# Will this change to a Trainium2 kernel pass its check?

The kernel runs 3 model parts in a row (gemma270, modernb, openelm) on the 8 cores of one Trainium2 chip. It is written with Tile and Bass and kept as a source tree under src/, which a build step joins into one file. The check builds it, runs it in the instruction-level simulator with the race detector on, and compares the outputs with a reference. The source before the change passes.

## The change

~~~diff
--- a/src/gemma/order.py
+++ b/src/gemma/order.py
@@ -86,7 +86,7 @@
     if l == 0:
         k.stream.send(2, window=NARROW)
         send(k, 1, a)
-        k.stream.send(1, behind=[a.ks], last=2)
+        k.stream.send(1, behind=[a.ks], last=1)
     else:
         k.stream.send(5, last=1)
 def gated(k, l, a, b, w):
--- a/src/modernb/config.py
+++ b/src/modernb/config.py
@@ -14,5 +14,6 @@
 MIX, OUT, MEAN, SUMS = 0, 5, 6, 4
 IDLE = 3
 GATE = (0, 1, 2, 3)
-DOWN, ROWS = 7, (5, 6)
+DOWN = 7, 5
+SIDE = D // 2
 
--- a/src/modernb/mlp.py
+++ b/src/modernb/mlp.py
@@ -1,7 +1,7 @@
 from concourse import mybir
-from src.common.arena import spread, wide
+from src.common.arena import wide
 from src.common.order import Section
-from src.modernb.config import CH, DOWN, EACH, GATE, HT, OWN, ROWS
+from src.modernb.config import CH, DOWN, EACH, GATE, HT, OWN, SIDE
 ACT = mybir.ActivationFunctionType
 ALU = mybir.AluOpType
 def gate(k, w):
@@ -28,12 +28,22 @@
             made.append(s.dve(nc.vector.tensor_tensor(pl.hid[:, 3 * i : 3 * i + 3, :], gel[:], wide(own[1], [3, OWN]), ALU.mult)))
         nc.scalar.preload_act_table_set("natural_log_exp_and_others")
         s.ends(pe=[w.gate, w.up, pl.h2, *banks], act=[banks[0], banks[2], *pl.gel], dve=[banks[1], banks[3], *pl.gel, pl.hid])
+def halves(k):
+    return [[wide(k.arena.bank[i], [SIDE // 2])[OWN * g : OWN * g + OWN] for i in DOWN] for g in range(2)]
+def seed(k):
+    nc, pl, y = k.nc, k.m, halves(k)
+    each = 128 // 4
+    for half in range(2):
+        for ch in range(CH):
+            for g in range(2):
+                at = each * (2 * g + half)
+                nc.tensor.matmul(y[g][half][:, ch::CH], pl.xb[:, ch, :], k.c.eye[:, at : at + each], start=ch == 0, stop=False)
 def down(k, w):
-    nc, pl = k.nc, k.m
-    y = wide(k.arena.bank[DOWN], [CH, OWN])
-    for m in range(CH):
+    nc, pl, y = k.nc, k.m, halves(k)
+    for half, copy in enumerate((nc.vector.tensor_copy, nc.scalar.copy)):
         for i in range(HT):
-            nc.tensor.matmul(y[:, m, :], w.down[:, i, m::CH], pl.hid[:, i, :], start=i == 0, stop=i == HT - 1)
-    nc.vector.tensor_tensor(pl.y[:], pl.x[:], y, ALU.add)
-    spread(k, pl.rows[:], pl.y[:], ROWS)
+            for g in range(2):
+                at = SIDE * g + SIDE // 2 * half
+                nc.tensor.matmul(y[g][half], pl.hid[:, i, :], w.down[:, i, at : at + SIDE // 2], start=False, stop=i == HT - 1)
+        copy(pl.rows[:, SIDE // 2 * half : SIDE // 2 * (half + 1)], wide(k.arena.bank[DOWN[half]], [SIDE // 2]))
 
--- a/src/modernb/out.py
+++ b/src/modernb/out.py
@@ -3,6 +3,7 @@
 from src.common.arena import wide
 from src.common.order import Section
 from src.common.pulse import beat
+from src.modernb import mlp
 from src.modernb.config import CH, D, EPS, IDLE, MEAN, OUT, OWN, PAIRS, SUMS
 ALU = mybir.AluOpType
 def project(k, w):
@@ -17,8 +18,9 @@
         s.wait(nc.vector, s.pe(mm))
         s.wait(nc.tensor, s.dve(nc.vector.tensor_tensor(pl.xb[:], pl.x[:], y, ALU.add)))
         added = s.dve(nc.vector.tensor_tensor(pl.x[:], pl.x[:], y, ALU.add))
+        mlp.seed(k)
         s.wait(nc.vector, added, norms.sums(k, s, total, pl.xb))
-        beat(k, IDLE, 3, 4)
+        beat(k, IDLE, 1, 4)
         mean = total.unsqueeze(1).broadcast_to(every)
         centered = s.dve(nc.vector.scalar_tensor_tensor(pl.c[:], mean, -1.0 / D, pl.x[:], ALU.mult, ALU.add))
         rooted = norms.root(k, s, pl.rs[:], squared, c.eps(D, EPS), norms.squares(k, s, squared, pl.c[:], pl.sq[:], [centered]))
--- a/src/modernb/plan.py
+++ b/src/modernb/plan.py
@@ -1,7 +1,7 @@
 from src.common.arena import BF16, F32, P
 from src.common.gains import Gains
 from src.common.stream import blocks, grouped, groups, packed, together
-from src.modernb.config import ALL, CH, D, EACH, HALO, HT, OWN, PAIRS, RUNS
+from src.modernb.config import ALL, CH, D, EACH, HALO, HT, OWN, PAIRS, RUNS, SIDE
 class Plan:
     def __init__(self, k):
         k.arena.shelf["work"].reopen()
@@ -35,8 +35,7 @@
         self.h2 = work("m_h2", [P, CH, OWN])
         self.gel = [work(f"m_gel{i}", [P, 3, OWN]) for i in range(2)]
         self.hid = work("m_hid", [P, HT, OWN])
-        self.y = work("m_y", [P, CH, OWN])
-        self.rows = work("m_rows", [OWN, D])
+        self.rows = work("m_rows", [2 * OWN, SIDE])
         self.y1 = k.nc.dram_tensor("y1_all", [8, OWN, D], BF16)
 class Weights:
     def __init__(self, k):
--- a/src/openelm/order.py
+++ b/src/openelm/order.py
@@ -2,11 +2,13 @@
 from concourse import mybir
 from src.common.flow import Flow
 from src.gemma.config import GROUPS
+from src.modernb.config import SIDE
 from src.openelm import attn, cache, mlp, out, qkv
 from src.openelm.config import ALL, CORES, THIRDS, WIDE
+SIDES = [(64 * i, slice(SIDE * i, SIDE * i + SIDE)) for i in range(2)]
 def layer(k):
     nc, pl, w = k.nc, k.e, k.ew
-    k.x.scatter("last", (pl.last[:], k.m.rows[40:, :], "R (S b) f -> S (b R) f", {"b": 3}))
+    k.x.scatter("last", *((pl.last[:, cols], k.m.rows[at + 40 : at + 64, :], "R (S b) f -> S (b R) f", {"b": 3}) for at, cols in SIDES))
     k.stream.send(behind=[k.m.rows])
     with Flow(k, "e") as flow:
         for i in range(9):
@@ -45,7 +47,7 @@
 def outputs(k, rank):
     y0 = k.g.y0[:, :].rearrange("(i r q) d -> r i q d", r=8, q=2)[rank]
     own = [(y0[t.g.first // 2 : (t.g.first + t.n) // 2], t.out[:]) for t in k.g.tok.values()]
-    return [*own, (k.m.y1[rank, :, :], k.m.rows[:])]
+    return [*own, *((k.m.y1[rank, :, cols], k.m.rows[at : at + 64, :]) for at, cols in SIDES)]
 def parts(pl, rank):
     if rank == 0:
         return []
~~~

## Review

The hunk in src/modernb/out.py places mlp.seed before the norm and cuts a beat from 3 to 1. In which banks do y, total, squared and the beat lie, and which waits stand before the seed's matmuls?

~~~text
$ cat -n src/modernb/out.py | sed -n '1,50p'
1	from concourse import mybir
2	from src.common import norms
3	from src.common.arena import wide
4	from src.common.order import Section
5	from src.common.pulse import beat
6	from src.modernb.config import CH, D, EPS, IDLE, MEAN, OUT, OWN, PAIRS, SUMS
7	ALU = mybir.AluOpType
8	def project(k, w):
9	    nc, pl, c = k.nc, k.m, k.c
10	    by, bm, bs = (k.arena.bank[i] for i in (OUT, MEAN, SUMS))
11	    with Section(k, "m_out") as s:
12	        y, total, squared, every = wide(by, [CH, OWN]), wide(bm, [OWN]), wide(bs, [OWN]), [128, CH, OWN]
13	        for m in range(CH):
14	            for i in range(PAIRS):
15	                mm = nc.tensor.matmul(y[:, m, :], w.o[:, i, m::CH], pl.mix[:, i, :], start=i == 0, stop=i == PAIRS - 1)
16	        beat(k, IDLE, 2, 4)
17	        s.wait(nc.vector, s.pe(mm))
18	        s.wait(nc.tensor, s.dve(nc.vector.tensor_tensor(pl.xb[:], pl.x[:], y, ALU.add)))
19	        added = s.dve(nc.vector.tensor_tensor(pl.x[:], pl.x[:], y, ALU.add))
20	        s.wait(nc.vector, added, norms.sums(k, s, total, pl.xb))
21	        beat(k, IDLE, 3, 4)
22	        mean = total.unsqueeze(1).broadcast_to(every)
23	        centered = s.dve(nc.vector.scalar_tensor_tensor(pl.c[:], mean, -1.0 / D, pl.x[:], ALU.mult, ALU.add))
24	        rooted = norms.root(k, s, pl.rs[:], squared, c.eps(D, EPS), norms.squares(k, s, squared, pl.c[:], pl.sq[:], [centered]))
25	        s.wait(nc.vector, centered)
26	        gained = s.dve(nc.vector.tensor_tensor(pl.cg[:], pl.c[:], pl.norm2[0].unsqueeze(2).broadcast_to(every), ALU.mult))
27	        beat(k, IDLE, 4, 4)
28	        s.wait(nc.vector, gained, rooted)
29	        s.dve(nc.vector.tensor_tensor(pl.h2[:], pl.cg[:], pl.rs[:].unsqueeze(1).broadcast_to(every), ALU.mult))
30	        s.ends(
31	            pe=[w.o, pl.mix, pl.xb, pl.sq, c.ones, by, bm, bs],
32	            dve=[pl.x, pl.xb, pl.c, pl.cg, pl.rs, pl.h2, pl.norm2.cols, by, bm],
33	            act=[pl.c, pl.sq, pl.rs, c.epsilon, bs],
34	        )
~~~

Lines 10-19 showed y in bank OUT, two vector reads of it, and a tensor wait naming the first read alone; OUT is 5 in the config hunk and DOWN now holds 5. The same hunk gives the others: total lies in bank 6 (MEAN), squared in 4 (SUMS) and the beat in 3 (IDLE). Where is Section from line 4 defined?

~~~text
$ grep -rnE 'class Section|Section\(|mlp\.(seed|down|gate)|out\.project|last=|def (send|wide|beat|sums|squares|scatter)\b' src
src/modernb/norm.py:9:    with Section(k, f"m_stats{n}") as s:
src/modernb/norm.py:28:    with Section(k, "m_residual") as s:
src/modernb/mlp.py:10:    with Section(k, "m_gate") as s:
src/modernb/order.py:45:        out.project(k, w)
src/modernb/order.py:46:        mlp.gate(k, w)
src/modernb/order.py:47:        mlp.down(k, w)
src/modernb/attn.py:11:    with Section(k, "m_score") as s:
src/modernb/attn.py:43:    with Section(k, "m_clear") as s:
src/modernb/attn.py:48:    with Section(k, "m_mix") as s:
src/modernb/enter.py:10:    with Section(k, "m_small", alone=True) as s:
src/modernb/enter.py:20:    with Section(k, "m_mask") as s:
src/modernb/qkv.py:47:    with Section(k, f"m_values{tile}") as s:
src/modernb/out.py:11:    with Section(k, "m_out") as s:
src/gemma/proj.py:14:    with Section(k, name) as s:
src/gemma/norm.py:10:    with Section(k, "root") as s:
src/gemma/query.py:30:    with Section(k, f"g{l}_roots_{t.g.name}") as s:
src/gemma/kv.py:19:    with Section(k, "kv") as s:
src/gemma/order.py:89:        k.stream.send(1, behind=[a.ks], last=2)
src/gemma/order.py:91:        k.stream.send(5, last=1)
src/gemma/order.py:139:def send(k, l, t):
src/gemma/attn.py:14:    with Section(k, f"g{l}_score{b}") as s:
src/gemma/load.py:8:    with Section(k, f"g_rows_{t.g.name}", alone=True) as s:
src/gemma/load.py:12:    with Section(k, f"g_turns_{t.g.name}", alone=True) as s:
src/gemma/load.py:21:    with Section(k, f"g_small_{which[0].raw.name}", alone=True) as s:
src/gemma/load.py:26:    with Section(k, "g_key_places", alone=True) as s:
src/gemma/load.py:31:    with Section(k, "g_row_places", alone=True) as s:
src/gemma/load.py:37:    with Section(k, "g_mask") as s:
src/gemma/load.py:43:    with Section(k, f"g_enter_{t.g.name}") as s:
src/gemma/load.py:52:    with Section(k, f"g_angles_{t.g.name}") as s:
src/common/arena.py:52:def wide(bank, dims, at=0):
src/common/gains.py:28:    with Section(k, "gains") as s:
src/common/stream.py:47:    def send(self, most=None, after=(), behind=(), last=None, window=WINDOW):
src/common/order.py:10:class Section:
src/common/consts.py:19:    with Section(k, "consts") as s:
src/common/pulse.py:5:def beat(k, bank, count, width=1, behind=None):
src/common/pulse.py:7:    with Section(k, "pulse") as s:
src/common/exchange.py:13:    def scatter(self, slot, *sends):
src/common/norms.py:10:def squares(k, s, total, x, sq, ready):
src/common/norms.py:16:def sums(k, s, total, x):
src/openelm/mlp.py:21:    with Section(k, "e_gate") as s:
(58 lines in all)
~~~

The grep placed Section at src/common/order.py:10, the callers at src/modernb/order.py:45-47 and the sender at src/common/stream.py:47. Hazards so far: the seed's write to bank 5 against the second vector read, bank 7's owner, and the queue order. Does Section order anything beyond the explicit waits?

~~~text
$ cat -n src/common/order.py | sed -n '1,80p'
1	LANES = ("pe", "act", "dve", "pool", "load")
2	SETS = 2
3	class Lanes:
4	    def __init__(self, tc):
5	        self.sets = [{lane: tc.alloc_semaphore(f"s{i}_{lane}") for lane in LANES} for i in range(SETS)]
6	        self.turn = 0
7	    def next(self):
8	        self.turn += 1
9	        return self.sets[self.turn % SETS]
10	class Section:
11	    def __init__(self, k, name, alone=False):
12	        self.k, self.name, self.alone = k, name, alone
13	        self.count, self.seen, self.table = dict.fromkeys(LANES, 0), {}, {}
14	    def __enter__(self):
15	        if self.k.flow:
16	            return self
17	        self.sems = {"load": self.k.tc.alloc_semaphore(self.name)} if self.alone else self.k.lanes.next()
18	        self.guard = self.k.tc.tile_critical(name=self.name, done=self.table)
19	        self.guard.__enter__()
20	        return self
21	    def __exit__(self, *error):
22	        return None if self.k.flow else self.guard.__exit__(*error)
23	    def mark(self, lane, inst, by=1):
24	        if self.k.flow:
25	            assert lane != "load", "no loads in a flow"
26	            return lane, 0
27	        inst.then_inc(self.sems[lane], by)
28	        self.count[lane] += by
29	        return lane, self.count[lane]
30	    def pe(self, inst):
31	        return self.mark("pe", inst)
32	    def act(self, inst):
33	        return self.mark("act", inst)
34	    def dve(self, inst):
35	        return self.mark("dve", inst)
36	    def pool(self, inst):
37	        return self.mark("pool", inst)
38	    def load(self, inst):
39	        return self.mark("load", inst, 16)
40	    def wait(self, engine, *points):
41	        for lane, n in points:
42	            if self.seen.get((id(engine), lane), 0) < n:
43	                self.seen[id(engine), lane] = n
44	                engine.wait_ge(self.sems[lane], n)
45	    def done(self, point, *tensors):
46	        if self.k.flow:
47	            return
48	        lane, n = point
49	        listed = {t[:].tensor.name: t[:] for t in tensors}
50	        self.table.setdefault((self.sems[lane], n), []).extend(listed.values())
51	    def ends(self, **lanes):
52	        if self.k.flow:
53	            return
54	        for lane in LANES:
55	            if self.count[lane]:
56	                self.done((lane, self.count[lane]), *lanes.pop(lane, ()))
57	        assert not lanes, f"{self.name}: no marks on {list(lanes)}"
~~~

The first grep named src/modernb/order.py:45-47 as where project, gate and down follow each other. What stands between them and in the lines around?

~~~text
$ cat -n src/modernb/order.py | sed -n '1,60p'
1	from src import ahead
2	from src.common.flow import Flow
3	from src.common.pulse import beat
4	from src.common.stream import NARROW
5	from src.gemma import rows
6	from src.gemma.config import GROUPS
7	from src.modernb import attn, enter, mlp, norm, out, qkv
8	from src.modernb.config import HALO, OWN
9	def layer(k):
10	    w = k.mw
11	    a, b = (k.g.tok[g] for g in GROUPS)
12	    enter.receive(k)
13	    with Flow(k, "m_ahead"):
14	        ahead.constants(k)
15	        for tokens, banks in ((a, (5, 6)), (b, (2, 3))):
16	            rows.turn(k, tokens, banks)
17	        attn.clear(k)
18	        beat(k, 3, 2, 4)
19	    k.stream.send(behind=[k.m.hand])
20	    with Flow(k, "m") as flow:
21	        flow.settle(("act", "dve"), k.m.own, k.m.halo)
22	        flow.settle(("pe",), k.m.own, k.m.halo, w.v, w.o, w.gate, w.up, w.down)
23	        beat(k, 3, 6, 4, k.m.halo[:, :128])
24	        for n in (HALO, OWN):
25	            norm.stats(k, n)
26	        for n in (HALO, OWN):
27	            norm.center(k, n)
28	        norm.turn(k, HALO)
29	        beat(k, 3, 2, 4)
30	        norm.turn(k, OWN)
31	        norm.residual(k)
32	        beat(k, 3, 2, 4)
33	        keyed, asked = qkv.keys(k, w), qkv.queries(k, w)
34	        next(keyed), next(asked), next(keyed), next(asked)
35	        qkv.values(k, w, 0)
36	        attn.score(k)
37	        for i in range(3):
38	            attn.soft(k, i)
39	        qkv.values(k, w, 1)
40	        for step in (attn.scale, attn.turn):
41	            for i in range(3):
42	                step(k, i)
43	        attn.mix(k)
44	        beat(k, 3, 1, 4)
45	        out.project(k, w)
46	        mlp.gate(k, w)
47	        mlp.down(k, w)
48	        flow.witness()
49	    k.stream.free(w.k, w.q, w.v, w.o, w.gate, w.up, w.down)
50	    k.stream.send(4, window=NARROW)
~~~

Lines 15-44 of src/common/order.py drop marks and waits inside a Flow, and src/modernb/order.py:20-47 runs project, gate and down in Flow m; order.py:50 sends again. The explicit waits therefore decide nothing here. How does Flow, imported at line 2, record accesses and derive the waits?

~~~text
$ cat -n src/common/flow.py | sed -n '1,80p'
1	import numpy as np
2	from src.common.arena import WIDTH
3	QUEUES = {"tensor": "pe", "scalar": "act", "vector": "dve", "gpsimd": "pool"}
4	LANES = list(QUEUES.values())
5	class Op:
6	    def __init__(self, lane, at, engine, method, args, kwargs):
7	        self.lane, self.at, self.engine, self.method, self.args, self.kwargs = lane, at, engine, method, args, kwargs
8	        self.waits, self.marked, self.value, self.tensors, self.known = [], False, 0, {}, None
9	class Queue:
10	    def __init__(self, flow, lane, engine):
11	        self.flow, self.lane, self.engine = flow, lane, engine
12	    def __getattr__(self, method):
13	        return lambda *args, **kwargs: self.flow.add(self.lane, self.engine, method, args, kwargs)
14	class Recorder:
15	    def __init__(self, flow, nc):
16	        self.nc = nc
17	        for queue, lane in QUEUES.items():
18	            setattr(self, queue, Queue(flow, lane, getattr(nc, queue)))
19	    def __getattr__(self, name):
20	        return getattr(self.nc, name)
21	class Memory:
22	    def __init__(self):
23	        self.writer = {}
24	        self.reader = {}
25	        self.bank = {}
26	    def words(self, table, key):
27	        if key not in table:
28	            table[key] = np.full((4, 512), -1, np.int32)
29	        return table[key]
30	class Flow:
31	    def __init__(self, k, name):
32	        self.k, self.name = k, name
33	        self.ops, self.order, self.memory = [], {lane: [] for lane in LANES}, Memory()
34	        self.known = {lane: dict.fromkeys(LANES, -1) for lane in LANES}
35	        self.uses = {}
36	    def __enter__(self):
37	        assert not self.k.flow, "a flow is open"
38	        self.nc, self.k.flow = Recorder(self, self.k.nc), self
39	        return self
40	    def __exit__(self, *error):
41	        self.k.flow = None
42	        if not error[0]:
43	            self.issue()
44	    def settle(self, lanes, *but):
45	        queues = {lane: queue for queue, lane in QUEUES.items()}
46	        for lane in lanes:
47	            op = Op(lane, len(self.order[lane]), getattr(self.nc.nc, queues[lane]), None, (), {t.name for t in but})
48	            op.known = dict(self.known[lane]) | {lane: op.at}
49	            self.ops.append(op)
50	            self.order[lane].append(op)
51	    def witness(self):
52	        self.settle(("pool",))
53	        self.ops[-1].args = ("all",)
54	    def unwritten(self):
55	        names = [n for n, uses in self.uses.items() if not any(out for _, out, _ in uses) and self.k.arena.where[n][0] != "psum"]
56	        return [next(op.tensors[n] for op in self.ops if n in op.tensors) for n in names]
57	    def outside(self, number, lane, but):
58	        reads, writes = [], []
59	        for name, uses in self.uses.items():
60	            mine = next((n for n, _, user in uses if user == lane), -1)
61	            if mine < number or name in but or self.k.arena.where[name][0] == "psum":
62	                continue
63	            tensor = next(op.tensors[name] for op in self.ops if name in op.tensors)
64	            first, written, user = uses[0]
65	            if written and user == lane:
66	                writes.append(tensor)
67	            elif not any(written and n < mine for n, written, _ in uses):
68	                reads.append(tensor)
69	        return reads, writes
70	    def place(self, ap):
71	        where = self.k.arena.where.get(ap.tensor.name)
72	        assert where, f"{ap.tensor.name} has no place in the arena"
73	        space, base, size = where
74	        width = WIDTH[ap.dtype]
75	        row = size // width
76	        (step, count), *dims = ap.ap
77	        first, at = divmod(ap.offset, row)
78	        last = first + (step // row) * (count - 1) if count > 1 else first
79	        groups = list(range(first // 32, last // 32 + 1))
80	        at = np.array([at])
~~~

Are banks compared as whole banks or as byte ranges?

~~~text
$ cat -n src/common/flow.py | sed -n '81,140p'
81	        for step, count in dims:
82	            at = np.unique((at[:, None] + step * np.arange(count if step else 1)[None, :]).ravel())
83	        words = (base + at * width) // 2
84	        if space == "psum":
85	            return groups, sorted({int(w) // 1024 for w in words})
86	        if width == 4:
87	            words = np.concatenate([words, words + 1])
88	        return groups, {int(b): words[words // 512 == b] % 512 for b in np.unique(words // 512)}
89	    def add(self, lane, engine, method, args, kwargs):
90	        op = Op(lane, len(self.order[lane]), engine, method, args, kwargs)
91	        number, memory = len(self.ops), self.memory
92	        self.ops.append(op)
93	        self.order[lane].append(op)
94	        named = [(i == 0, a) for i, a in enumerate(args)] + [(n in ("out", "accum_out"), a) for n, a in kwargs.items()]
95	        operands = [(out, a) for out, a in named if hasattr(a, "tensor") and hasattr(a, "ap")]
96	        needs, placed = {}, []
97	        for out, a in sorted(operands, key=lambda operand: operand[0]):
98	            self.uses.setdefault(a.tensor.name, []).append((number, out, lane))
99	        for out, a in operands:
100	            op.tensors[a.tensor.name] = a.tensor
101	            groups, words = self.place(a)
102	            placed.append((out, groups, words))
103	            if isinstance(words, list):
104	                for other in LANES:
105	                    if other != lane:
106	                        last = max(memory.bank.get((b, g, other), -1) for b in words for g in groups)
107	                        needs[other] = max(needs.get(other, -1), last)
108	                continue
109	            for block, w in words.items():
110	                found = set(np.unique(memory.words(memory.writer, block)[np.ix_(groups, w)]).tolist()) - {-1}
111	                for other in (self.ops[n] for n in found):
112	                    if other.lane != lane or lane != "pe":
113	                        needs[other.lane] = max(needs.get(other.lane, -1), other.at)
114	                if out:
115	                    for other in LANES:
116	                        if other != lane and (block, other) in memory.reader:
117	                            last = int(memory.reader[block, other][np.ix_(groups, w)].max())
118	                            needs[other] = max(needs.get(other, -1), last)
119	        self.wait(op, {other: at for other, at in needs.items() if at > self.known[lane][other]})
120	        for out, groups, words in placed:
121	            if isinstance(words, list):
122	                memory.bank.update({(b, g, lane): op.at for b in words for g in groups})
123	                continue
124	            for block, w in words.items():
125	                table = memory.words(memory.writer, block) if out else memory.words(memory.reader, (block, lane))
126	                table[np.ix_(groups, w)] = number if out else op.at
127	        return op
128	    def wait(self, op, needs):
129	        known = self.known[op.lane]
130	        wanted = {other: self.order[other][at] for other, at in needs.items()}
131	        for other, last in wanted.items():
132	            if not any(o != other and w.known[other] >= last.at for o, w in wanted.items()):
133	                last.marked = True
134	                op.waits.append(last)
135	        for last in wanted.values():
136	            for lane in LANES:
137	                known[lane] = max(known[lane], last.known[lane])
138	        op.known = dict(known) | {op.lane: op.at}
139	    def issue(self):
140	        sems, table, last = self.k.lanes.next(), {}, {}
~~~

The first grep placed the sender at src/common/stream.py:47, and the change cuts last from 2 to 1 in a gemma call of it. What do most, behind, last and window decide about which loads are issued, and can fewer loads leave a weight unsent?

~~~text
$ cat -n src/common/stream.py | sed -n '1,80p'
1	from src.common.arena import BF16
2	RING, PIECE, WINDOW = 8, 5 * 1024, 15 * 1024
3	NARROW = 10 * 1024
4	class Load:
5	    def __init__(self, tensor, dst, src, span):
6	        self.tensor, self.dst, self.src, self.span = tensor, dst, src, span
7	        if len(dst.shape) == 2:
8	            size = span.stop - span.start
9	            cut = next(n for n in (1, 2, 4, 8) if size <= n * PIECE)
10	            self.pieces = [(slice(i, None, cut),) for i in range(cut)]
11	        else:
12	            count, parts = (*dst.shape, 1)[1:3]
13	            size = (span.stop - span.start) // count
14	            step, cut = max(1, PIECE // size), -(-size // PIECE)
15	            cuts = [slice(parts * i // cut, parts * (i + 1) // cut) for i in range(cut)]
16	            self.pieces = [(slice(None), slice(i, min(i + step, count)), part)[: len(dst.shape)] for i in range(0, count, step) for part in cuts]
17	        self.bytes = (span.stop - span.start) // len(self.pieces)
18	class Stream:
19	    def __init__(self, k):
20	        self.k, self.shelf, self.loads, self.sent, self.turn, self.live = k, k.arena.shelf["ring"], [], 0, 0, {}
21	        self.sems = [k.tc.alloc_semaphore(f"stream{i}") for i in range(RING)]
22	    def plan(self, name, shape, src, rows=slice(None), view=None):
23	        size = 2
24	        for n in shape[1:]:
25	            size *= n
26	        if self.shelf.at + size > self.shelf.end:
27	            self.shelf.reopen()
28	        first = self.shelf.at
29	        tensor = self.shelf.put(name, shape, BF16)
30	        self.loads.append(Load(tensor, view(tensor[:]) if view else tensor[rows], src, range(first, self.shelf.at)))
31	        return tensor
32	    def ready(self, most, last):
33	        out = []
34	        rest = self.sent + (most or 0) - 1
35	        for load in self.loads[self.sent : self.sent + (most or len(self.loads))]:
36	            held = [other for name, other in self.live.items() if name != load.tensor.name]
37	            if any(load.span.start < other.stop and other.start < load.span.stop for other in held):
38	                break
39	            self.live[load.tensor.name] = load.span
40	            count = last if last and self.sent == rest else len(load.pieces)
41	            out += [(load, load.pieces.pop(0)) for _ in range(count)]
42	            self.sent += not load.pieces
43	        return out
44	    def next(self):
45	        self.turn += 1
46	        return self.sems[self.turn % RING]
47	    def send(self, most=None, after=(), behind=(), last=None, window=WINDOW):
48	        nc, table, count, under_way, points = self.k.nc, {}, {}, [], []
49	        todo = self.ready(most, last)
50	        if not todo:
51	            return
52	        with self.k.tc.tile_critical(name=f"stream{self.turn}", done=table):
53	            for tensors, nop in ((after, nc.sync.clobber_nop), (behind, nc.sync.keepalive_nop)):
54	                if tensors:
55	                    nop([nc.sync.lower_ap(t[:]) for t in tensors])
56	            for load, piece in todo:
57	                while under_way and sum(size for size, _ in under_way) + load.bytes > window:
58	                    nc.sync.wait_ge(*under_way.pop(0)[1])
59	                sem = self.next()
60	                count[sem.name] = count.get(sem.name, 0) + 16
61	                points.append((sem, count[sem.name]))
62	                under_way.append((load.bytes, points[-1]))
63	                nc.sync.dma_start(load.dst[piece], load.src[piece]).then_inc(sem, 16)
64	                table[points[-1]] = [load.tensor[:]]
65	            table[points[0]].extend(t[:] for t in (*after, *behind))
66	    def come(self, *tensors):
67	        sem, nc = self.next(), self.k.nc
68	        with self.k.tc.tile_critical(name="come", done={(sem, 1): [t[:] for t in tensors]}):
69	            nc.sync.keepalive_nop([nc.sync.lower_ap(t[:]) for t in tensors]).then_inc(sem, 1)
70	    def left(self, *tensors):
71	        sem, nc, ones = self.next(), self.k.nc, self.k.c.ones
72	        with self.k.tc.tile_critical(name="left", done={(sem, 1): [t[:] for t in (*tensors, ones)]}):
73	            nc.sync.clobber_nop([nc.sync.lower_ap(t[:]) for t in tensors])
74	            nc.sync.keepalive_nop([nc.sync.lower_ap(ones[:])]).then_inc(sem, 1)
75	    def end(self):
76	        assert self.sent == len(self.loads), f"not loaded: {[load.tensor.name for load in self.loads[self.sent :]]}"
77	    def free(self, *tensors):
78	        for tensor in tensors:
79	            del self.live[tensor.name]
80	def packed(matrix, rows=128):
~~~

Lines 103-108 and 119-122 of flow.py make each lane wait for the other lanes' latest use of a bank in the same groups of 32 partitions, so the seed waits for the second vector read of bank 5. stream.py:40-42 leaves a load current while pieces remain. Who else uses rows, DOWN, ROWS, scatter slots, and which sends follow?

~~~text
$ grep -rnE 'm\.rows|pl\.(rows|y)\b|m\.y\b|\bDOWN\b|\bROWS\b|stream\.(send|plan)|scatter\(|received?\(|"last"|eye = |start=(ch|c|m|i|j) == 0, stop=False|start=False' src
src/modernb/config.py:17:DOWN, ROWS = 7, (5, 6)
src/modernb/mlp.py:4:from src.modernb.config import CH, DOWN, EACH, GATE, HT, OWN, ROWS
src/modernb/mlp.py:33:    y = wide(k.arena.bank[DOWN], [CH, OWN])
src/modernb/mlp.py:37:    nc.vector.tensor_tensor(pl.y[:], pl.x[:], y, ALU.add)
src/modernb/mlp.py:38:    spread(k, pl.rows[:], pl.y[:], ROWS)
src/modernb/order.py:12:    enter.receive(k)
src/modernb/order.py:19:    k.stream.send(behind=[k.m.hand])
src/modernb/order.py:50:    k.stream.send(4, window=NARROW)
src/modernb/attn.py:16:                mm = nc.tensor.matmul(ps, pl.q[:, 2 * i + j, :], pl.k[:, 2 * i + j, :], start=False, stop=True)
src/modernb/plan.py:44:            return k.stream.plan("m_w" + name, [P, rows // P, cols], packed(k.ins["modernb_w_" + name][:, :]), view=together)
src/modernb/plan.py:46:        self.o = k.stream.plan("m_wo", [P, D // P, D], blocks(k.ins["modernb_w_o"][:, :]))
src/modernb/plan.py:48:        self.down = k.stream.plan("m_wdown", [P, HT, D], groups(k.ins["modernb_w_down"][:, :], EACH), view=grouped(EACH))
src/modernb/enter.py:53:def receive(k):
src/modernb/enter.py:55:    k.x.scatter(
src/gemma/proj.py:4:from src.gemma.config import CH, DOWN, HALVES, HEADS, HT, OUT
src/gemma/proj.py:11:    project(k, f"g{l}_down_{t.g.name}{chunks[0]}", t, DOWN[t.g], pairs, [w.down, t.hid], chunks)
src/gemma/query.py:5:from src.gemma.config import CH, EPS, HALVES, HEADS, QUERY, ROWS
src/gemma/query.py:29:    nc, c, n, bank = k.nc, k.c, t.n, k.arena.bank[ROWS[t.g]]
src/gemma/config.py:18:ROWS = {A: 4, B: 7}
src/gemma/config.py:24:DOWN = {A: ((4, 0), (7, 0), (7, 256)), B: ((0, 0), (1, 0), (1, 256))}
src/gemma/order.py:8:from src.gemma.config import A, B, DOWN, ENTER, GROUPS, OUT
src/gemma/order.py:19:    k.stream.send(1)
src/gemma/order.py:21:    k.stream.send(2)
src/gemma/order.py:61:        k.stream.send(behind=[b.ks])
src/gemma/order.py:67:            norm.root(k, b, DOWN[B][2])
src/gemma/order.py:78:        k.stream.send(behind=[b.ks])
src/gemma/order.py:87:        k.stream.send(2, window=NARROW)
src/gemma/order.py:89:        k.stream.send(1, behind=[a.ks], last=2)
src/gemma/order.py:91:        k.stream.send(5, last=1)
src/gemma/order.py:116:    norm.weigh(k, a, DOWN[A][0], pl.norm[6 + l])
src/gemma/order.py:118:    norm.root(k, a, DOWN[A][1])
src/gemma/order.py:125:    norm.weigh(k, b, DOWN[B][0], pl.norm[6 + l])
src/gemma/order.py:127:        norm.root(k, a, DOWN[A][2])
src/gemma/order.py:129:    norm.root(k, b, DOWN[B][1])
src/gemma/attn.py:25:                    nc.tensor.matmul(out[:, n - 256 :], c.ident(), pl.causal[:], start=False, stop=False)
src/gemma/plan.py:71:            return k.stream.plan(name, shape, **split)
src/common/consts.py:9:        self.eye = put("c_eye", [P, P])
src/common/exchange.py:6:SLOTS = tuple(f"g{l}{g}{x}" for l in range(2) for g in "ab" for x in "kv") + ("hand", "last", "outs", "every", "parts")
src/common/exchange.py:13:    def scatter(self, slot, *sends):
src/common/matrices.py:9:    nc, m, eye = k.nc.vector, k.sq, k.c.eye
(63 lines in all)
~~~

The first grep placed scatter at src/common/exchange.py:13, and the change hands it two sends for slot last in place of one. What count does the receiver wait for, and is it derived from the number of sends?

~~~text
$ cat -n src/common/exchange.py | sed -n '1,70p'
1	from concourse import mybir
2	from concourse.libnrt import ArmIdentity
3	from concourse.replica_groups import get_dma_mask_from_physical
4	ALL = [list(range(8))]
5	CORES = 128
6	SLOTS = tuple(f"g{l}{g}{x}" for l in range(2) for g in "ab" for x in "kv") + ("hand", "last", "outs", "every", "parts")
7	class Exchange:
8	    def __init__(self, tc, collective):
9	        self.tc, self.c = tc, collective
10	        self.slot = dict(zip(SLOTS, collective.sems))
11	    def gather(self, slot, *sends):
12	        self.share(slot, "repeat", sends)
13	    def scatter(self, slot, *sends):
14	        self.share(slot, "rearrange", sends)
15	    def share(self, slot, how, sends):
16	        sem = self.slot[slot]
17	        total = sum(self.c.remote_dma_broadcast_einops(dst, src, remote_sem=sem, sizes=sizes, **{how: pattern}) for dst, src, pattern, sizes in sends)
18	        self.c.wait_inc(sem, total, acquire=[dst for dst, _, _, _ in sends])
19	    def first(self, slot, wanted, sends):
20	        sem = self.slot[slot]
21	        for arm in self.tc.SwitchCoreId([mybir.EngineType.Pool], n=CORES):
22	            rank, target = arm.logical % 8, chip_first(arm)
23	            engines = {core.logical % 8: get_dma_mask_from_physical(core.pa.phys, target.phys) for core in mates(arm)}
24	            for dst, src in sends(rank):
25	                self.c.remote_dma(dst, src, remote_sem=sem, pid=target.pnc, routing_id=target.rid, dma_engine_mask=engines[rank])
26	            if rank == 0:
27	                self.c.wait_inc(sem, sum(engines[r].bit_count() * len(sends(r)) for r in range(8)), acquire=wanted)
28	def mates(arm):
29	    return [ArmIdentity(int(arm) // 8 * 8 + i, n=CORES) for i in range(8)]
30	def chip_first(arm):
31	    return next(core.pa for core in mates(arm) if core.logical % 8 == 0)
32	def open_all(tc, destinations):
33	    return tc.collective(replica_groups=ALL, shared_outs=destinations, sems=len(SLOTS))
~~~

The first grep and the diff both point to src/gemma/order.py:89, where last falls from 2 to 1, with the send of 5 at line 91. In which order do these sends and the readers of the loads stand, and does a reader come before the remaining pieces are sent?

~~~text
$ cat -n src/gemma/order.py | sed -n '66,145p'
66	            norm.gained(k, b, pl.norm[l])
67	            norm.root(k, b, DOWN[B][2])
68	            norm.pre(k, b)
69	        query.project(k, l, a, w)
70	        list(query.turn(k, a))
71	        if l:
72	            list(kv.make(k, l, b, w))
73	        query.roots(k, l, a)
74	        query.minus(k, a)
75	        flow.witness()
76	    if l:
77	        send(k, l, b)
78	        k.stream.send(behind=[b.ks])
79	    with Flow(k, f"g{l}_attend") as flow:
80	        query.project(k, l, b, w)
81	        attend(k, l, a, b, w)
82	        gated(k, l, a, b, w)
83	        down(k, l, a, b, w)
84	        flow.witness()
85	    k.stream.free(w.k, w.v, w.q, w.o, w.gate, w.up, w.down)
86	    if l == 0:
87	        k.stream.send(2, window=NARROW)
88	        send(k, 1, a)
89	        k.stream.send(1, behind=[a.ks], last=2)
90	    else:
91	        k.stream.send(5, last=1)
92	def gated(k, l, a, b, w):
93	    nc, pl = k.nc, k.g
94	    norm.weigh(k, b, OUT[B][0], pl.norm[2 + l])
95	    gate.multiply(k, a, w, 0, False)
96	    norm.root(k, b, OUT[B][1])
97	    norm.post(k, b)
98	    norm.gained(k, b, pl.norm[4 + l])
99	    gate.multiply(k, a, w, 1, False)
100	    gate.multiply(k, a, w, 0, True)
101	    norm.root(k, b, OUT[B][2])
102	    norm.pre(k, b)
103	    gate.multiply(k, a, w, 1, True)
104	    nc.scalar.preload_act_table_set("gelu_apprx_tanh_and_others")
105	    gate.both(k, b, w, 0)
106	    for i in range(a.g.turns):
107	        gate.gelu(k, a, i)
108	    for i in range(b.g.turns):
109	        gate.gelu(k, b, i)
110	        if i + 1 < b.g.turns:
111	            gate.both(k, b, w, i + 1)
112	    nc.scalar.preload_act_table_set("natural_log_exp_and_others")
113	def down(k, l, a, b, w):
114	    pl = k.g
115	    proj.down(k, l, a, w)
116	    norm.weigh(k, a, DOWN[A][0], pl.norm[6 + l])
117	    proj.down(k, l, b, w, range(2))
118	    norm.root(k, a, DOWN[A][1])
119	    norm.post(k, a)
120	    if l == 0:
121	        norm.gained(k, a, pl.norm[1])
122	    else:
123	        hand.pick(k, a, 8, 32)
124	    proj.down(k, l, b, w, range(2, 5))
125	    norm.weigh(k, b, DOWN[B][0], pl.norm[6 + l])
126	    if l == 0:
127	        norm.root(k, a, DOWN[A][2])
128	        norm.pre(k, a)
129	    norm.root(k, b, DOWN[B][1])
130	    if l == 0:
131	        beat(k, 3, 2, 4)
132	        norm.post(k, b)
133	        list(kv.make(k, 1, a, k.gw[1]))
134	        beat(k, 3, 4, 4)
135	    else:
136	        hand.pick_ahead(k, b, 40, 32)
137	        hand.hand(k, (5, 6))
138	        norm.post(k, b)
139	def send(k, l, t):
140	    pl, name = k.g, f"g{l}{t.g.name}"
141	    k.x.gather(name + "k", (pl.keys[l][t.g][:].rearrange("p r e n -> p r (e n)"), t.ks[:].rearrange("p e n -> p (e n)"), "R p f -> S p R f", {}))
142	    k.x.gather(name + "v", (pl.vals[l][t.g][:], t.vs[:], "R (c p) f -> S (R p) c f", {"p": 16}))
143	def attend(k, l, a, b, w):
144	    pl, of = k.g, {i: t for t in (a, b) for i in t.g.tiles}
145	    score, mix = ({i: partial(f, k, l, of[i], i) for i in of} for f in (attn.score, attn.mix))
~~~

exchange.py:17-18 sums the increments over the sends, and gemma/order.py:78 and 89 show a send without a limit in layer 1 after the shortened one. The plan hunk moves m_rows, which openelm reads late; an unchanged line in it reopens shelf work. Which other plans reopen that shelf, and do e_ tiles lie on it?

~~~text
$ grep -rnE 'reopen|shelf|\("e_|f"e_' src
src/modernb/plan.py:7:        k.arena.shelf["work"].reopen()
src/modernb/plan.py:8:        work, side, const, wire = (k.arena.shelf[n].put for n in ("work", "side", "const", "wire"))
src/gemma/plan.py:23:    def late(self, shelf):
src/gemma/plan.py:24:        work, n, s = shelf.put, self.n, "_" + self.g.name
src/gemma/plan.py:30:        self.out = shelf.arena.shelf["side"].put("g_rows" + s, [n, D])
src/gemma/plan.py:31:        back = shelf.at
src/gemma/plan.py:36:        end, shelf.at = shelf.at, back
src/gemma/plan.py:39:        assert shelf.at <= end
src/gemma/plan.py:40:        shelf.at = end
src/gemma/plan.py:43:        work, wire, const = (k.arena.shelf[n].put for n in ("work", "wire", "const"))
src/gemma/plan.py:46:            at = [k.arena.shelf["work"].at + 2560 * j for j in (i, 2 + i)]
src/gemma/plan.py:55:            t.late(k.arena.shelf["work"])
src/gemma/plan.py:60:        self.places = k.arena.shelf["side"].put("g_places", [P, 256], F32)
src/gemma/plan.py:61:        self.place = k.arena.shelf["side"].put("g_place", [P, 1], F32)
src/common/arena.py:20:    def reopen(self):
src/common/arena.py:28:        assert self.at <= self.end, f"shelf {self.name} is full at {name}: {self.at - self.end} bytes over"
src/common/arena.py:36:        self.shelf = {name: Shelf(self, name) for name in MAP}
src/common/gains.py:6:    def __init__(self, k, name, names, width, each, add, times, shelf="side"):
src/common/gains.py:10:        self.raw = k.arena.shelf[shelf].put(f"{name}_raw", [self.rows, width])
src/common/gains.py:11:        self.cols = k.arena.shelf["const"].put(f"{name}_cols", [P, self.chunks, self.rows], F32)
src/common/stream.py:20:        self.k, self.shelf, self.loads, self.sent, self.turn, self.live = k, k.arena.shelf["ring"], [], 0, 0, {}
src/common/stream.py:26:        if self.shelf.at + size > self.shelf.end:
src/common/stream.py:27:            self.shelf.reopen()
src/common/stream.py:28:        first = self.shelf.at
src/common/stream.py:29:        tensor = self.shelf.put(name, shape, BF16)
src/common/stream.py:30:        self.loads.append(Load(tensor, view(tensor[:]) if view else tensor[rows], src, range(first, self.shelf.at)))
src/common/consts.py:8:        put = k.arena.shelf["const"].put
src/common/matrices.py:6:        put = k.arena.shelf["const"].put
src/openelm/plan.py:7:        wire, work, side, const = (k.arena.shelf[n].put for n in ("wire", "work", "side", "const"))
src/openelm/plan.py:8:        self.raw = side("e_raw", [ALL, 512], F32)
src/openelm/plan.py:9:        self.pick = const("e_pick", [ALL, OWN])
src/openelm/plan.py:10:        self.tail = const("e_tail", [NEW, P + KT * COLS])
src/openelm/plan.py:11:        self.angles = side("e_angles", [2, 4, 32])
src/openelm/plan.py:12:        self.turn = const("e_turn", [P, 2], F32)
src/openelm/plan.py:17:        k.arena.shelf["cache"].reopen()
src/openelm/plan.py:18:        self.keys = k.arena.shelf["cache"].put("e_keys", [P, PAIRS, KT // 2, P])
src/openelm/plan.py:19:        self.q2 = side("e_q2", [P, OWN, KV, 2, 4])
src/openelm/plan.py:20:        self.last = wire("e_last", [ALL, 768])
src/openelm/plan.py:21:        k.arena.shelf["work"].reopen()
src/openelm/plan.py:22:        self.x = work("e_x", [P, CH, OWN], F32)
(74 lines in all)
~~~

The answer is yes: src/openelm/plan.py:21-22 reopens shelf work and puts e_x there, while outputs still reads m_rows. Shared bytes and start flags of strided matmuls remain open. What stands before m_rows on shelf work, how large are the e_ tiles there, and do present matmuls already begin a bank once for several pieces?

~~~text
$ grep -rnE 'work\(f?"[em]_|^(D|OWN|HALO|CH|D, |OWN, |CH, |P,|P |ALL|HT|[A-Z]+, OWN|[A-Z]+, CH).* = |start=True, stop=False|self\.at = self\.' src
src/modernb/config.py:1:D, CH = 768, 6
src/modernb/config.py:3:HT, EACH = 9, 3
src/modernb/config.py:5:OWN, HALO = 64, 128
src/modernb/config.py:6:ALL = OWN + HALO
src/modernb/config.py:17:DOWN, ROWS = 7, (5, 6)
src/modernb/attn.py:15:                nc.tensor.matmul(ps, c.ident(), pl.band[:], start=True, stop=False)
src/modernb/plan.py:20:        self.stat = {OWN: work("m_stat_own", [OWN, 16], F32), HALO: work("m_stat_halo", [HALO, 16], F32)}
src/modernb/plan.py:21:        self.flat = {OWN: work("m_flat_own", [OWN, D]), HALO: work("m_flat_halo", [HALO, D])}
src/modernb/plan.py:22:        self.x = work("m_x", [P, CH, OWN], F32)
src/modernb/plan.py:23:        self.h = work("m_h", [P, CH, ALL])
src/modernb/plan.py:24:        self.kb, self.kt, self.ku = (work("m_" + n, [P, PAIRS, ALL]) for n in ("kb", "kt", "ku"))
src/modernb/plan.py:25:        self.k = work("m_k", [P, PAIRS, ALL])
src/modernb/plan.py:26:        self.qb, self.qt, self.qu = (work("m_" + n, [P, PAIRS, OWN]) for n in ("qb", "qt", "qu"))
src/modernb/plan.py:27:        self.v = [work(f"m_v{i}", [P, D]) for i in range(2)]
src/modernb/plan.py:28:        self.p = [work(f"m_p{i}", [P, 2, ALL]) for i in range(RUNS)]
src/modernb/plan.py:29:        self.pt = [work(f"m_pt{i}", [P, PAIRS, P]) for i in range(2)]
src/modernb/plan.py:30:        self.soft = [work(f"m_soft{i}", [P, 3, 2], F32) for i in range(RUNS)]
src/modernb/plan.py:31:        self.mix = work("m_mix", [P, PAIRS, OWN])
src/modernb/plan.py:32:        self.xb = work("m_xb", [P, CH, OWN])
src/modernb/plan.py:33:        self.c, self.sq = work("m_c", [P, CH, OWN], F32), work("m_sq", [P, CH, OWN])
src/modernb/plan.py:34:        self.cg, self.rs = work("m_cg", [P, CH, OWN], F32), work("m_rs", [P, OWN], F32)
src/modernb/plan.py:35:        self.h2 = work("m_h2", [P, CH, OWN])
src/modernb/plan.py:36:        self.gel = [work(f"m_gel{i}", [P, 3, OWN]) for i in range(2)]
src/modernb/plan.py:37:        self.hid = work("m_hid", [P, HT, OWN])
src/modernb/plan.py:38:        self.y = work("m_y", [P, CH, OWN])
src/modernb/plan.py:39:        self.rows = work("m_rows", [OWN, D])
src/gemma/config.py:1:D, CH = 640, 5
src/gemma/config.py:3:HT = 16
src/gemma/config.py:13:OWNER = [g for g in GROUPS for _ in g.keys]
src/gemma/config.py:24:DOWN = {A: ((4, 0), (7, 0), (7, 256)), B: ((0, 0), (1, 0), (1, 256))}
src/common/arena.py:21:        self.at = self.first
src/common/exchange.py:4:ALL = [list(range(8))]
src/openelm/config.py:1:D, CH, EACH = 1536, 12, 4
src/openelm/config.py:2:OWN, ALL = 3, 24
src/openelm/mlp.py:49:            nc.tensor.matmul(y[g][half], k.c.eye[: 32 * THIRDS, 32 * g : 32 * g + 32], pl.part[:, at], start=True, stop=False)
src/openelm/attn.py:12:        nc.tensor.matmul(wide(bank, [KT * COLS]), pl.tail[:, :128], pl.tail[:, 128:], start=True, stop=False)
src/openelm/plan.py:22:        self.x = work("e_x", [P, CH, OWN], F32)
src/openelm/plan.py:23:        self.sq = work("e_sq", [P, CH, OWN])
src/openelm/plan.py:24:        self.rs = work("e_rs", [P, OWN], F32)
src/openelm/plan.py:25:        self.xr = work("e_xr", [P, CH, OWN], F32)
(59 lines in all)
~~~

The last look showed m_rows last on shelf work, behind m_flat, m_x, m_h, m_k and others, while the four e_ tiles printed use OWN = 3; the list was cut at plan.py:25. openelm/mlp.py:49 starts y[g][half] from c.eye, and the flags of strided starts stayed unread. Does the changed kernel pass?

## Verdict

1. The change seeds banks 7 and 5 with the residual from xb, writes m_rows in two column halves, splits two transfers and sends one piece fewer early.
2. Bank 5 still holds y (out.py:10-19) when seed writes it. Inside Flow m explicit waits vanish (order.py:25-26, 42), but flow.py:103-108 and 120-122 make the tensor lane wait for the vector lane's latest use of bank 5, the second addition. The same rule orders the copies after the last matmuls.
3. Columns: w.o[:, i, m::CH] gives feature 6p + m; seed places column 32(2g + half) + j of chunk ch at 192(2g + half) + 6j + ch, which matches down.
4. Slot last: exchange.py:17-18 sums increments over both sends.
5. Stream: stream.py:34-42 keeps an unfinished load current; gemma/order.py:78 then sends without a limit. Whether the load has more than two pieces was not read; likely it does, so early readers are unaffected.
6. Shelf work is reopened (openelm/plan.py:21). m_rows lies behind large tiles (modernb/plan.py:20-39); printed e_ tiles are small (144 bytes for e_x: 12 x 3 x 4). Later ones were cut, so overlap is unlikely but open.
7. The heaviest open risk is start only at ch 0 with strided columns. It is right if start marks the whole bank row, which is likely but unread. Rounding the residual to BF16 likely stays within tolerance.

Forecast: passes.

## The check

~~~text
tile_stack_gemma270_modernb_openelm.py: 43 modules, 2069 lines
Relative error of output 0 in the simulator: 5.701e-03
Relative error of output 1 in the simulator: 6.702e-03
Relative error of output 2 in the simulator: 7.285e-03
1 passed
~~~

## What the pass rests on

The run passed with relative errors from 5.701e-03 to 7.285e-03. Safety rests most on the order of the seed after the vector reads of bank 5, kept by flow.py:103-108 under keys of bank, group and lane. How does src/common/arena.py, named by the grep at line 52, place a bank, so which key stands for bank 5?

~~~text
$ cat -n src/common/arena.py | sed -n '1,70p'
1	from math import prod
2	from concourse import mybir
3	F32, BF16 = mybir.dt.float32, mybir.dt.bfloat16
4	WIDTH = {F32: 4, BF16: 2}
5	P = 128
6	MAP = {
7	    "const": (0, 4 * 1024),
8	    "wire": (4 * 1024, 32 * 1024),
9	    "work": (36 * 1024, 44 * 1024),
10	    "side": (80 * 1024, 18 * 1024),
11	    "cache": (98 * 1024, 10 * 1024),
12	    "ring": (108 * 1024, 99 * 1024 + 512),
13	}
14	PSUM = (2, 3, 1, 1, 1)
15	class Shelf:
16	    def __init__(self, arena, name):
17	        self.arena, self.name = arena, name
18	        first, size = MAP[name]
19	        self.first, self.at, self.end = arena.base + first, arena.base + first, arena.base + first + size
20	    def reopen(self):
21	        self.at = self.first
22	    def put(self, name, shape, dtype=BF16):
23	        size = WIDTH[dtype]
24	        for n in shape[1:]:
25	            size *= n
26	        here = self.at
27	        self.at = here + (size + 31) // 32 * 32
28	        assert self.at <= self.end, f"shelf {self.name} is full at {name}: {self.at - self.end} bytes over"
29	        return self.arena.at(name, shape, dtype, here)
30	class Arena:
31	    def __init__(self, nc):
32	        self.nc = nc
33	        total = max(first + size for first, size in MAP.values())
34	        self.base = (nc.sbuf_base + 63) // 64 * 64
35	        nc.alloc_sbuf_tensor("slab", [P, self.base - nc.sbuf_base + total], mybir.dt.uint8)
36	        self.shelf = {name: Shelf(self, name) for name in MAP}
37	        self.bank = []
38	        self.where = {}
39	        for size in PSUM:
40	            tensor = nc.alloc_psum_tensor(f"psum{len(self.bank)}", [P, 512 * size], F32)
41	            self.where[tensor.name] = "psum", 2048 * len(self.bank), 2048 * size
42	            self.bank += [Bank(tensor, i) for i in range(size)]
43	    def at(self, name, shape, dtype, offset):
44	        tensor = self.nc.alloc_sbuf_tensor_at(name, list(shape), dtype, offset=offset)
45	        self.where[tensor.name] = "sbuf", offset, prod(shape[1:]) * WIDTH[dtype]
46	        return tensor
47	class Bank:
48	    def __init__(self, psum, i):
49	        self.psum, self.first = psum, 512 * i
50	    def __getitem__(self, _):
51	        return self.psum[:]
52	def wide(bank, dims, at=0):
53	    return cut(bank.psum[:, bank.first + at :], dims)
54	def spread(k, rows, chunks, banks):
55	    count, n = chunks.shape[1:]
56	    for i, (bank, copy) in enumerate(zip(banks, (k.nc.vector.tensor_copy, k.nc.scalar.copy))):
57	        flat = wide(k.arena.bank[bank], [count, 64])[:n]
58	        for c in range(count):
59	            k.nc.tensor.matmul(flat[:, c, :], chunks[:, c, :], k.c.eye[:, 64 * i : 64 * i + 64], start=True, stop=True)
60	        part = rows[:, 64 * count * i : 64 * count * i + 64 * count]
61	        copy(part.rearrange("p (d c) -> p d c", c=count), flat.rearrange("p c d -> p d c"))
62	def half(bank, dims):
63	    return cut(bank.psum[:, bank.first : bank.first + 512].bitcast(BF16), dims)
64	def cut(ap, dims):
65	    size = 1
66	    for n in dims:
67	        size *= n
68	    ap = ap[:, :size]
69	    if len(dims) == 1:
70	        return ap
~~~

Lines 14 and 37-42 place bank 5 alone in its own PSUM tensor at 2048 * 5 bytes, so flow.py:85 gives it key 5. The start of the seed reaches that bank only in its second half. Where does the library name the race detector of the simulator?

~~~text
$ grep -rnE 'RaceCondition|race_detect|detect_race|vector.?clock|happens.?before' lib/concourse
(library or docs, not printed)
~~~

The result points to lib/concourse/race_detector.pyi, where RaceCondition stands at line 41 and PsumBankConflict at line 44. When does the detector call two accesses a conflict, and does a PSUM bank shared by a writer and a reader fall under PsumBankConflict?

~~~text
$ cat -n lib/concourse/race_detector.pyi | sed -n '1,80p'
(library or docs, not printed)
~~~

The stub names clocks at lines 25 and 73. Its lines 44-49 give PsumBankConflict two cases: two engines that use the same bank in the same group of 32 partitions without an order between them, where a read counts too and the bytes need not overlap, or two matmuls from different row tiles that write it. The first case fits bank 5. What does the check report once the seed forgets the vector lane's accesses to bank 5?

The seed writes bank 5 while y of the output projection may still be read there. The explicit wait in out.py covers the first addition alone and vanishes in a Flow; the order comes from flow.py:103-108, where the tensor lane waits for the vector lane's latest access to bank 5, the second addition into pl.x. Erasing that record just before the seed takes away this one wait. The seed's matmuls on bank 5 then stand unordered against the vector read of y, which the race detector should report for bank 5.

~~~diff
--- a/src/modernb/mlp.py
+++ b/src/modernb/mlp.py
@@ -33,6 +33,7 @@
 def seed(k):
     nc, pl, y = k.nc, k.m, halves(k)
     each = 128 // 4
+    k.flow.memory.bank.update({(5, g, "dve"): -1 for g in range(4)})
     for half in range(2):
         for ch in range(CH):
             for g in range(2):
~~~

The build should succeed and the run should end in a data race, likely PsumBankConflict or RaceCondition, between a seed matmul writing bank 5 (psum5) and the vector engine's second addition reading y there.

~~~text
tile_stack_gemma270_modernb_openelm.py: 43 modules, 2070 lines
E   concourse.bass_interp.WorkerRaceCondition: Worker process crashed during simulation: 1 (exit code 1), 2 (exit code 1), 3 (exit code 1), 4 (exit code 1), 5 (exit code 1), 6 (exit code 1), 7 (exit code 1), 8 (exit code 1)
E   Worker 1 raised bass_rust.PsumBankConflict: PSUM bank conflict (core 0): DVE READ(psum5) and the earlier PE WRITE(psum5) both use PSUM bank 5, partitions 0-31, and nothing orders them: the earlier instruction is PE instruction #2061 and engine DVE is only synchronized with PE instructions through #2042. Two engines may not access one 2048-byte PSUM bank within the same 32-partition quadrant at the same time, reads included and whether or not their bytes overlap (here partitions 0-63 on PE and 0-127 on DVE): the bank is one single-ported RAM per partition and the hardware does not arbitrate. On trn2 the NEFF runs to completion and NRT reports TRAINIUM_NC_ERROR_TYPE_PSUM_COLLISION (NRT_EXEC_COMPLETED_WITH_ERR, code 1004), a colliding read can return corrupted data and a colliding Activation or DVE write is mostly dropped; measured for every pairing of a PE write, an Activation read or write and a DVE read or write in one block, clean across quadrants and across banks. Order the two with a semaphore wait, or put them on different banks. (neuron-cc's scheduler fences such pairs, in a
E   Prior Instruction I-3888 :  PE Matmult out=[dt.float32@psum5_set+2:[[512, 64], [6, 32]]] in=[dt.bfloat16@timed_kernel/c_eye_96_set+32:[[128, 128], [1, 32]], dt.bfloat16@timed_kernel/m_xb_235_set+128:[[384, 128], [1, 64]]] start_tensor_calc=False stop_tensor_calc=False tile_size=(128, 64) tile_position=(0, 0)  layer=timed_kernel
E   Current Instruction I-3870 : DVE TensorTensor out=[dt.float32@timed_kernel/m_x_215_set:[[384, 128], [1, 384]]] in=[dt.float32@timed_kernel/m_x_215_set:[[384, 128], [1, 384]], dt.float32@psum5_set:[[512, 128], [1, 384]]] op=AluOpType.add  update:S[s1_dve]++1 layer=timed_kernel
E   Prior WRITE AP: PhysicalAccessPattern(ap=[[512, 64], [6, 32]], offset=2, dtype=dt.float32, dynamic_ap_info=None, memref='psum5', memsetref='psum5_set', shape_register=None, bass_ap=None)
E   Current READ AP: PhysicalAccessPattern(ap=[[512, 128], [1, 384]], offset=0, dtype=dt.float32, dynamic_ap_info=None, memref='psum5', memsetref='psum5_set', shape_register=None, bass_ap=None)
E   Prior Instruction Traceback:
E     File "test_sim_stack_gemma270_modernb_openelm.py", line 1161, in test_tile_stack_gemma270_modernb_openelm
E       _rtest()
E     File "test_sim_stack_gemma270_modernb_openelm.py", line 867, in test_tile_stack_gemma270_modernb_openelm
E       _ret = tile_stack_gemma270_modernb_openelm_kernel(tc, ins, outs)
E     File "src/main.py:12, in tile_stack_gemma270_modernb_openelm_kernel
E       schedule__run(tc, ins, outs)
E     File "src/schedule.py:16, in schedule__run
E       modernb_order__layer(k)
E     File "src/modernb/order.py:20, in modernb_order__layer
E       with common_flow__Flow(k, "m") as flow:
E     File "src/common/flow.py:43, in __exit__
E       self.issue()
E     File "src/common/flow.py:158, in issue
E       inst = getattr(op.engine, op.method)(*op.args, **op.kwargs)
E   Current Instruction Traceback:
E     File "test_sim_stack_gemma270_modernb_openelm.py", line 1161, in test_tile_stack_gemma270_modernb_openelm
E       _rtest()
E     File "test_sim_stack_gemma270_modernb_openelm.py", line 867, in test_tile_stack_gemma270_modernb_openelm
E       _ret = tile_stack_gemma270_modernb_openelm_kernel(tc, ins, outs)
E     File "src/main.py:12, in tile_stack_gemma270_modernb_openelm_kernel
E       schedule__run(tc, ins, outs)
E     File "src/schedule.py:16, in schedule__run
E       modernb_order__layer(k)
E     File "src/modernb/order.py:20, in modernb_order__layer
E       with common_flow__Flow(k, "m") as flow:
E     File "src/common/flow.py:43, in __exit__
E       self.issue()
E     File "src/common/flow.py:158, in issue
E       inst = getattr(op.engine, op.method)(*op.args, **op.kwargs)
E   (The other workers' errors are in this exception's `raised`, and on stderr.)
1 failed
~~~

## Why

In its second half the seed writes bank 5 (psum5), where the output projection's y is read by two vector additions. Inside Flow m the explicit waits of src/modernb/out.py vanish; src/common/flow.py:103-108 makes the tensor lane wait for the vector lane's latest recorded access to that bank, the second addition. The changed kernel passed; with the vector lane's record for bank 5 erased just before the seed, worker 1 raised PsumBankConflict between a seed matmul's write and the second addition's read. The runs do not isolate the start flags at ch 0, the place of m_rows on shelf work, or the shortened send in src/gemma/order.py.

In these runs, tensor writes to a bank that the vector engine had read passed while Flow kept its record of those reads, and failed once that record was erased for bank 5.

Read before the verdict: src/modernb/out.py:1-50, src/common/order.py:1-80, src/modernb/order.py:1-60, src/common/flow.py:1-80, src/common/flow.py:81-140, src/common/stream.py:1-80, src/common/exchange.py:1-70, src/gemma/order.py:66-145.
